# Will this change to a Trainium2 kernel pass its check?

The kernel runs 3 model parts in a row (beit, qwen317, starcoder3) on the 8 cores of one Trainium2 chip. It is written with Tile and Bass and kept as a source tree under src/, which a build step joins into one file. The check builds it, runs it in the instruction-level simulator with the race detector on, and compares the outputs with a reference. The source before the change passes.

## The change

~~~diff
--- a/src/beit/fold.py
+++ b/src/beit/fold.py
@@ -32,6 +32,8 @@
     for j in range(FT):
         mm = nc.matmul(k.bank(3)[0:1, 128:256], b[:, j : j + 1], w[:, 2, j, :], start=j == 0, stop=j == FT - 1)
     mm.then_inc(s["w_b"], 1)
+def value_pe(k):
+    nc, s = k.nc.tensor, k.sem
     nc.wait_ge(s["w_d"], 4)
     nc.matmul(k.bank(2)[:, 0:128], k.sb("b_one")[0:1, :], k.sb("b_vrow")[0:1, :], start=True, stop=True).then_inc(s["w_b"], 1)
 def first_dve(k):
--- a/src/beit/ln1.py
+++ b/src/beit/ln1.py
@@ -76,7 +76,9 @@
             t.then_inc(s["l_tr"], 1)
         if i == 0:
             fold.bias_pe(k)
-            clock.spin(k, 7, 4)
+            clock.spin(k, 2, 4)
+        if i == 4:
+            fold.value_pe(k)
         if i == TILES:
             nc.wait_ge(s["w_d"], 5)
             consts.pe(k, 1)
--- a/src/common/consts.py
+++ b/src/common/consts.py
@@ -8,7 +8,7 @@
 WIDTH = tuple(sum(n for _, n in pack) for pack in PACKS)
 SEMS = ("c_pool", "c_d", "c_v0", "c_v1", "c_v2", "c_p")
 VECS = (7, 8, 9)
-PLACE = ((7, 0), (2, 0), (2, 64))
+PLACE = ((3, 600), (2, 0), (2, 64))
 MASKED = -1e30
 def rows():
     return [("ident", (128, 128), BF), ("flip", (128, 128), BF), ("pick", (128, 16), BF), ("spread", (128, 240), BF), ("ident32", (128, 128), F32), ("ones", (128, 128), BF),
--- a/src/main.py
+++ b/src/main.py
@@ -47,13 +47,13 @@
         k.sem = sems.take(tc, LOCAL, REMOTE)
         used = [n for n in plan.tensors if n not in (*second.FIRST_USED, *third.FIRST_USED)]
         end1, end2, end3 = (k.sem[f"end{n}"] for n in (1, 2, 3))
-        with tc.tile_critical(name="attention", done={(end1, 1): k.memory(used), (end1, 2): [k.y0_all[:, :]]}):
+        with tc.tile_critical(name="attention", done={(end1, 1): k.memory(used)}):
             first.sp(k)
             first.pe(k)
             first.act(k)
             first.dve(k)
             first.pool(k)
-        with tc.tile_critical(name="hidden", done={(end2, 1): k.memory(second.USED), (end2, 2): [k.y1_all[:, :]]}):
+        with tc.tile_critical(name="hidden", done={(end2, 1): k.memory(second.USED), (end2, 2): [k.y0_all[:, :], k.y1_all[:, :]]}):
             second.sp(k)
             second.pe(k)
             second.act(k)
--- a/src/sections/first.py
+++ b/src/sections/first.py
@@ -14,7 +14,7 @@
     k.nc.tensor.wait_ge(k.sem["c_pool"], 4)
     clock.spin(k, 3, 6)
     consts.pe(k, 0)
-    clock.spin(k, 3, 3)
+    clock.spin(k, 2, 3)
     b_ln1.pe(k)
     b_attn.pe(k)
     b_oproj.pe(k)
@@ -127,8 +127,6 @@
     q_qkv.value_pool(k, 1)
     for a in (0, 1):
         q_oproj.empty_pool(k, a)
-    for a in range(5):
-        b_tail.rows_pool(k, a)
     for a in (0, 1):
         q_oproj.norm_pool(k, a)
 def sp(k):
@@ -141,7 +139,4 @@
     for name, count in (("x_p", 4), ("t_a", 9), ("root", counts.ROOT_QMLP + 2), ("x_d", 6), ("h2_in0", 16)):
         k.nc.sync.wait_ge(k.sem[name], count)
     k.nc.sync.nop().then_inc(k.sem["end1"], 1)
-    for name, count in (("y0_in0", 32), ("y0_in1", 48)):
-        k.nc.sync.wait_ge(k.sem[name], count)
-    k.nc.sync.nop().then_inc(k.sem["end1"], 1)
 
--- a/src/sections/second.py
+++ b/src/sections/second.py
@@ -1,3 +1,4 @@
+from src.beit import tail as b_tail
 from src.beit.load import END as BEIT_END
 from src.common import mlp, stream
 from src.qwen import load as q_load
@@ -7,7 +8,7 @@
 from src.star import norm as s_norm
 Q, S = q_mlp.M, s_mlp.M
 FIRST_USED = ("q_recv", "q_y1T", "q_y1", "m_hid", "m_silu", "s_mom", "s_t", "s_h", "s_h_all", "s_wup", "s_wdown", "s_bd", "s_res", "s_part", "s_recv")
-USED = (*FIRST_USED, "ident", "pick", "ones32", "twos32", "eps5", "eps6", "warm", "vecs2", "q_h2_all", "q_wgu", "q_wdown", "q_part", "q_x1T",
+USED = (*FIRST_USED, "b_y0", "ident", "pick", "ones32", "twos32", "eps5", "eps6", "warm", "vecs2", "q_h2_all", "q_wgu", "q_wdown", "q_part", "q_x1T",
         "r_sq", "r_g", "r_tok", "r_rs")
 def pe(k):
     for u in (0, 1, 2):
@@ -65,6 +66,8 @@
     s_norm.norm_dve(k, 1)
     mlp.down_dve(k, S, 0)
 def pool(k):
+    for a in range(5):
+        b_tail.rows_pool(k, a)
     mlp.down_pool(k, Q, 0)
     s_norm.norm_pool(k, 0)
     mlp.down_pool(k, Q, 1)
@@ -80,7 +83,7 @@
     for name, count in (("m_ed", 7), ("m_ea", 7), ("f_p", 6)):
         sp.wait_ge(k.sem[name], count)
     sp.nop().then_inc(k.sem["end2"], 1)
-    for name, count in (("y1_in", 64),):
+    for name, count in (("y0_in0", 32), ("y0_in1", 48), ("y1_in", 64)):
         sp.wait_ge(k.sem[name], count)
     sp.nop().then_inc(k.sem["end2"], 1)
 
~~~

## Review

The diff splits value_pe from bias_pe and issues it at i == 4 in src/beit/ln1.py, so the wait on w_d 4 moves down the tensor engine's stream. This look starts at that hunk: what stands ahead of the moved call?

~~~text
$ cat -n src/beit/ln1.py | sed -n '1,80p'
1	from src.beit import fold, load
2	from src.beit.config import FT, TILES
3	from src.common import clock, consts, stream
4	from src.common.counts import ROOT_LN1, STAT_LN1
5	from src.common.kit import ACT, ADD, MUL, SUB
6	SEMS = ("l_z", "l_st", "l_hn", "l_tr", "l_ev", "l_qk", "l_v", "l_qe", "l_ve")
7	def dve(k):
8	    nc, s = k.nc.vector, k.sem
9	    x, bn, mv = k.sb("b_x"), k.sb("b_bn"), k.sb("b_mv")
10	    for i in range(TILES + 4):
11	        if i < TILES:
12	            stream.landed(k, nc, load.X[i])
13	            for c in range(2):
14	                nc.bn_stats(out=bn[:, i, c, :], in_=x[:, i, c * 512 : (c + 1) * 512]).then_inc(s["l_st"], 1)
15	            nc.wait_ge(s["l_st"], 2 * i + 2)
16	            nc.bn_aggr(out=mv[:, i, :], in_=bn[:, i, :, :]).then_inc(s["stat"], 1)
17	        if i == 0:
18	            fold.first_dve(k)
19	            normalize(k, 0)
20	        if 2 <= i <= TILES:
21	            normalize(k, i - 1)
22	        if i == 3:
23	            fold.bias_dve(k)
24	        if i == 4:
25	            fold.value_dve(k)
26	        if i == TILES + 3:
27	            consts.vecs_dve(k, 1)
28	            consts.vecs_dve(k, 2)
29	        if i >= 4:
30	            n = i - 4
31	            nc.wait_ge(s["l_v"], n + 1)
32	            if n == 0:
33	                nc.wait_ge(s["w_d"], 5)
34	            nc.tensor_tensor(k.sb("b_v")[:, n, :], k.bank(6 + n % 2)[:, 0:128], k.sb("b_bvb")[:], ADD).then_inc(s["l_ve"], 1)
35	def normalize(k, n):
36	    nc, s, rs = k.nc.vector, k.sem, k.sb("b_rs")[:, n : n + 1]
37	    nc.wait_ge(s["root"], ROOT_LN1 + n + 1)
38	    nc.reciprocal(rs, rs).then_inc(s["flip"], 1)
39	    nc.wait_ge(s["flip"], ROOT_LN1 + n + 1)
40	    nc.tensor_scalar(k.sb("b_h")[:, n, :], k.sb("b_x")[:, n, :], k.sb("b_mv")[:, n, 0:1], rs, SUB, MUL).then_inc(s["l_hn"], 1)
41	def zeros_dve(k):
42	    for head in range(2):
43	        other = slice(64 - head * 64, 128 - head * 64)
44	        k.nc.vector.memset(k.sb("b_qT")[other, head, :], 0.0).then_inc(k.sem["l_z"], 1)
45	def act(k):
46	    nc, s, hT = k.nc.scalar, k.sem, k.sb("b_hT")
47	    for i in range(TILES + 3):
48	        if i < TILES:
49	            nc.wait_ge(s["stat"], STAT_LN1 + i + 1)
50	            nc.activation(k.sb("b_rs")[:, i : i + 1], k.sb("b_mv")[:, i, 1:2], ACT.Sqrt, bias=k.sb("eps6")[:]).then_inc(s["root"], 1)
51	        if i == 0:
52	            fold.scale_act(k)
53	        if 2 <= i <= TILES + 1:
54	            n = i - 2
55	            nc.wait_ge(s["l_tr"], n + 1)
56	            nc.activation(hT[:, :, n * 128 : (n + 1) * 128], k.bank_bf(n % 2).rearrange("p (j t) -> p j t", j=FT), ACT.Copy).then_inc(s["l_ev"], 1)
57	        if i >= 3:
58	            n = i - 3
59	            ps, at = k.bank(4 + n % 2), slice(n * 128, (n + 1) * 128)
60	            nc.wait_ge(s["l_qk"], 2 * n + 2)
61	            if n == 0:
62	                nc.wait_ge(s["w_d"], 3)
63	            for head in range(2):
64	                own = slice(head * 64, head * 64 + 64)
65	                nc.activation(k.sb("b_qT")[own, head, at], ps[own, 0:128], ACT.Identity, bias=k.sb("b_q8")[own], scale=0.125).then_inc(s["l_qe"], 1)
66	            nc.activation(k.sb("b_kT")[:, at], ps[:, 128:256], ACT.Identity, bias=k.sb("b_kb")[:]).then_inc(s["l_qe"], 1)
67	def pe(k):
68	    nc, s, h, hT, w = k.nc.tensor, k.sem, k.sb("b_h"), k.sb("b_hT"), k.sb("b_wf")
69	    for i in range(TILES + 1):
70	        if i < TILES:
71	            nc.wait_ge(s["l_hn"], i + 1)
72	            if i >= 2:
73	                nc.wait_ge(s["l_ev"], i - 1)
74	            for j in range(FT):
75	                t = nc.transpose(k.bank_bf(i % 2)[:, j * 128 : (j + 1) * 128], h[:, i, j::FT], k.sb("ident")[:])
76	            t.then_inc(s["l_tr"], 1)
77	        if i == 0:
78	            fold.bias_pe(k)
79	            clock.spin(k, 7, 4)
80	        if i == TILES:
~~~

At i == 4 in pe of src/beit/ln1.py the moved call would follow the transposes for tile 4, behind wait l_hn 5; the dve loop issues bias_dve at i == 3 and value_dve at i == 4. The lines after 80, cut off, were not shown. This look reads them: which PE instructions follow at i == 4, and which banks and waits do they use?

~~~text
$ cat -n src/beit/ln1.py | sed -n '80,130p'
80	        if i == TILES:
81	            nc.wait_ge(s["w_d"], 5)
82	            consts.pe(k, 1)
83	            consts.pe(k, 2)
84	            clock.spin(k, 3, 4)
85	        if i >= 1:
86	            n = i - 1
87	            if n == 0:
88	                nc.wait_ge(s["w_pool"], FT - len(fold.ON_ACT))
89	                nc.wait_ge(s["w_act"], len(fold.ON_ACT))
90	            nc.wait_ge(s["l_ev"], n + 1)
91	            if n >= 2:
92	                nc.wait_ge(s["l_qe"], 3 * (n - 1))
93	                nc.wait_ge(s["l_ve"], n - 1)
94	            at = slice(n * 128, (n + 1) * 128)
95	            for m in range(3):
96	                for j in range(FT):
97	                    wj, hj = w[:, m, j, :], hT[:, j, at]
98	                    out = k.bank(6 + n % 2)[:, 0:128] if m == 2 else k.bank(4 + n % 2)[:, m * 128 : (m + 1) * 128]
99	                    mm = nc.matmul(out, hj if m == 2 else wj, wj if m == 2 else hj, start=j == 0, stop=j == FT - 1)
100	                mm.then_inc(s["l_v" if m == 2 else "l_qk"], 1)
~~~

At i == 4 value_pe now comes before the n == 3 matmuls; those wait on l_qe 6 and l_ve 2, and write banks 5 and 7. dve waits l_v n+1, and n == 0 needs w_d 5. src/beit/fold.py from the diff holds both ends: in which dve step do w_d 4 and w_d 5 arise, and which w_b count does value_dve wait for?

~~~text
$ cat -n src/beit/fold.py | sed -n '1,75p'
1	from src.beit import load
2	from src.beit.config import FT
3	from src.common import consts, stream
4	from src.common.consts import VECS, column
5	from src.common.kit import ACT, ADD, F32, MUL
6	SEMS = ("w_pool", "w_act", "w_b", "w_d")
7	ON_ACT = (1, 3, 5, 7)
8	def ready(k, engine, n=3):
9	    for m in range(n):
10	        stream.landed(k, engine, load.WQKV + m)
11	def scale_pool(k):
12	    nc, s = k.nc.gpsimd, k.sem
13	    nc.wait_ge(s["w_d"], 1)
14	    ready(k, nc)
15	    for j in range(FT):
16	        if j not in ON_ACT:
17	            nc.tensor_scalar(k.sb("b_wf")[:, :, j, :], k.sb("b_wqkv")[:, :, j, :], k.sb("b_g32")[:, j : j + 1], 0.0, MUL, ADD).then_inc(s["w_pool"], 1)
18	def scale_act(k):
19	    nc, s = k.nc.scalar, k.sem
20	    nc.wait_ge(s["w_d"], 1)
21	    ready(k, nc)
22	    for j in ON_ACT:
23	        nc.activation(k.sb("b_wf")[:, :, j, :], k.sb("b_wqkv")[:, :, j, :], ACT.Copy, scale=k.sb("b_g32")[:, j : j + 1]).then_inc(s["w_act"], 1)
24	def bias_pe(k):
25	    nc, s, w, b = k.nc.tensor, k.sem, k.sb("b_wqkv"), k.sb("b_gb")[:, 1, :]
26	    nc.wait_ge(s["w_d"], 1)
27	    ready(k, nc)
28	    for n in range(2):
29	        for j in range(FT):
30	            mm = nc.matmul(k.bank(3)[:, n : n + 1], w[:, n, j, :], b[:, j : j + 1], start=j == 0, stop=j == FT - 1)
31	    mm.then_inc(s["w_b"], 1)
32	    for j in range(FT):
33	        mm = nc.matmul(k.bank(3)[0:1, 128:256], b[:, j : j + 1], w[:, 2, j, :], start=j == 0, stop=j == FT - 1)
34	    mm.then_inc(s["w_b"], 1)
35	    nc.wait_ge(s["w_d"], 4)
36	    nc.matmul(k.bank(2)[:, 0:128], k.sb("b_one")[0:1, :], k.sb("b_vrow")[0:1, :], start=True, stop=True).then_inc(s["w_b"], 1)
37	def first_dve(k):
38	    nc, s = k.nc.vector, k.sem
39	    nc.wait_ge(s["b_ga"], 32)
40	    nc.memset(k.sb("b_one")[0:1, :], 1.0)
41	    nc.tensor_copy(k.sb("b_g32")[:], k.sb("b_gb")[:, 0, :]).then_inc(s["w_d"], 1)
42	def bias_dve(k):
43	    nc, s = k.nc.vector, k.sem
44	    nc.wait_ge(s["w_b"], 2)
45	    consts.vecs_dve(k, 0)
46	    nc.wait_ge(s["c_d"], VECS[0])
47	    nc.tensor_scalar(k.sb("b_q8")[:], k.bank(3)[:, 0:1], column(k, "beit_b_q", 0), 0.125, ADD, MUL).then_inc(s["w_d"], 1)
48	    nc.tensor_scalar(k.sb("b_kb")[:], k.bank(3)[:, 1:2], column(k, "beit_b_k", 0), 0.0, ADD, ADD).then_inc(s["w_d"], 1)
49	    nc.tensor_copy(k.sb("b_vrow")[0:1, :], k.bank(3)[0:1, 128:256]).then_inc(s["w_d"], 1)
50	def value_dve(k):
51	    nc, s = k.nc.vector, k.sem
52	    nc.wait_ge(s["w_b"], 3)
53	    stream.landed(k, nc, load.BV)
54	    nc.tensor_tensor(k.sb("b_bvb")[:], k.bank(2)[:, 0:128], k.sb("b_bv")[:], ADD).then_inc(s["w_d"], 1)
~~~

w_d 5 comes from value_dve after w_b 3, at dve i == 4. PE at i == 4 waits l_hn 5 if TILES exceeds 4, and dve issues normalize(4) at i == 5. Hazards: that cycle; sharing in bank 3 and bank 2; b_y0 and y0_all completion; pool order. What is TILES, and who else increments l_hn or w_b, or reaches the LN1 and fold functions?

~~~text
$ grep -rnE '\bTILES\b.*=|"l_hn"|"w_b"|b_ln1\.|ln1\.(pe|dve)|value_dve|bias_dve|bias_pe' src
src/qwen/config.py:2:TILES, FT, MT = T // 128, D // 128, FF // 128
src/main.py:31:LOCAL = [*stream.names(), *counts.SEMS, *consts.SEMS, *b_load.SEMS, *b_fold.SEMS, *b_ln1.SEMS, *b_attn.SEMS, *b_oproj.SEMS, *b_mlp.SEMS, *b_tail.SEMS,
src/sections/first.py:18:    b_ln1.pe(k)
src/sections/first.py:52:    b_ln1.act(k)
src/sections/first.py:81:    b_ln1.zeros_dve(k)
src/sections/first.py:82:    b_ln1.dve(k)
src/beit/config.py:2:TILES, FT, MT = T // 128, D // 128, FF // 128
src/beit/fold.py:6:SEMS = ("w_pool", "w_act", "w_b", "w_d")
src/beit/fold.py:24:def bias_pe(k):
src/beit/fold.py:31:    mm.then_inc(s["w_b"], 1)
src/beit/fold.py:34:    mm.then_inc(s["w_b"], 1)
src/beit/fold.py:36:    nc.matmul(k.bank(2)[:, 0:128], k.sb("b_one")[0:1, :], k.sb("b_vrow")[0:1, :], start=True, stop=True).then_inc(s["w_b"], 1)
src/beit/fold.py:42:def bias_dve(k):
src/beit/fold.py:44:    nc.wait_ge(s["w_b"], 2)
src/beit/fold.py:50:def value_dve(k):
src/beit/fold.py:52:    nc.wait_ge(s["w_b"], 3)
src/beit/ln1.py:6:SEMS = ("l_z", "l_st", "l_hn", "l_tr", "l_ev", "l_qk", "l_v", "l_qe", "l_ve")
src/beit/ln1.py:23:            fold.bias_dve(k)
src/beit/ln1.py:25:            fold.value_dve(k)
src/beit/ln1.py:40:    nc.tensor_scalar(k.sb("b_h")[:, n, :], k.sb("b_x")[:, n, :], k.sb("b_mv")[:, n, 0:1], rs, SUB, MUL).then_inc(s["l_hn"], 1)
src/beit/ln1.py:71:            nc.wait_ge(s["l_hn"], i + 1)
src/beit/ln1.py:78:            fold.bias_pe(k)
src/star/config.py:2:TILES, FT, MT = T // 128, D // 128, FF // 128
~~~

TILES in src/beit/config.py line 2 is T // 128, so T decides; the grep shows line 40 of src/beit/ln1.py as the one increment of l_hn, and value_pe's matmul as the third w_b increment. This look reads the config, following that line: is T // 128 larger than 4, so that PE waits for l_hn 5 at i == 4?

~~~text
$ cat -n src/beit/config.py | sed -n '1,20p'
1	T, D, HEADS, DH, FF = 640, 1024, 2, 64, 512
2	TILES, FT, MT = T // 128, D // 128, FF // 128
3	EPS = 1e-6
4	OWN = 80
5	ORDER = (3, 4, 0, 1, 2)
6	SLOT = {tile: a for a, tile in enumerate(ORDER)}
7	EARLY = 2
8	EARLY_ROWS = 16 * EARLY
~~~

Yes: T is 640, so TILES is 640 / 128 = 5 and PE at i == 4 waits l_hn 5 before value_pe; normalize(4) stands at dve i == 5, behind value_dve. The diff also moves PLACE[0] to bank 3, 600. What unit is that offset, and what do pe and vecs_dve in src/common/consts.py write, read and wait for?

~~~text
$ cat -n src/common/consts.py | sed -n '1,75p'
1	from concourse import mybir
2	from src.common.kit import ADD, BF, F32, FREE
3	PACKS = (
4	    (("beit_b_q", 1), ("beit_b_k", 1)),
5	    (("beit_g_m", 8), ("beit_b_m", 8), ("beit_b_up", 4), ("beit_b_down", 8), ("beit_ls_m", 8)),
6	    (("qwen317_g_a", 16), ("qwen317_g_m", 16), ("starcoder3_g_m", 24), ("starcoder3_b_m", 24), ("starcoder3_b_up", 6)),
7	)
8	WIDTH = tuple(sum(n for _, n in pack) for pack in PACKS)
9	SEMS = ("c_pool", "c_d", "c_v0", "c_v1", "c_v2", "c_p")
10	VECS = (7, 8, 9)
11	PLACE = ((7, 0), (2, 0), (2, 64))
12	MASKED = -1e30
13	def rows():
14	    return [("ident", (128, 128), BF), ("flip", (128, 128), BF), ("pick", (128, 16), BF), ("spread", (128, 240), BF), ("ident32", (128, 128), F32), ("ones", (128, 128), BF),
15	            *((f"vecs{p}", (128, w), F32) for p, w in enumerate(WIDTH)),
16	            ("mask", (128, 128), BF), ("warm", (128, 8), F32), ("ones32", (128, 1), F32), ("twos32", (128, 1), F32), ("eps6", (128, 1), F32), ("eps5", (128, 1), F32)]
17	def column(k, name, j, n=1):
18	    for p, pack in enumerate(PACKS):
19	        at = 0
20	        for other, count in pack:
21	            if other == name:
22	                return k.sb(f"vecs{p}")[:, at + j : at + j + n]
23	            at += count
24	    raise KeyError(name)
25	def loads(k, engine, p):
26	    at = 0
27	    for name, n in PACKS[p]:
28	        src = k.ins[name][:].rearrange("(j f) -> j f", f=128)
29	        engine.dma_start(out=k.sb(f"vec_rows{p}")[at : at + n, :], in_=src).then_inc(k.sem[f"c_v{p}"], 16)
30	        at += n
31	def pool(k):
32	    nc, s = k.nc.gpsimd, k.sem["c_pool"]
33	    for name in ("ident", "flip", "mask"):
34	        nc.memset(k.sb(name)[:], 0.0).then_inc(s, 1)
35	    differ, least = mybir.AluOpType.not_equal, mybir.AluOpType.is_ge
36	    for n, (name, step, base, op, fill) in enumerate((("ident", -1, 0, differ, 1.0), ("flip", 1, -127, differ, 1.0), ("mask", -1, 0, least, MASKED))):
37	        t = k.sb(name)[:]
38	        nc.wait_ge(s, n + 1)
39	        nc.affine_select(out=t, in_=t, pattern=[[step, 128]], compare_op=op, fill=fill, base=base, channel_multiplier=1).then_inc(s, 1)
40	def dve(k):
41	    nc, s = k.nc.vector, k.sem
42	    for name, value in (("eps6", 1e-6), ("eps5", 1e-5), ("ones", 1.0), ("ones32", 1.0), ("twos32", 2.0), ("spread", 0.0)):
43	        nc.memset(k.sb(name)[:], value).then_inc(s["c_d"], 1)
44	def turned(k, p):
45	    return k.bank_bf(PLACE[p][0])[:, PLACE[p][1] : PLACE[p][1] + WIDTH[p]]
46	def vecs_dve(k, p):
47	    k.nc.vector.wait_ge(k.sem["c_p"], 3 if p else 1)
48	    k.nc.vector.tensor_copy(k.sb(f"vecs{p}")[:], turned(k, p)).then_inc(k.sem["c_d"], 1)
49	def dve_late(k):
50	    nc, s, ident = k.nc.vector, k.sem, k.sb("ident")
51	    nc.wait_ge(s["c_pool"], 4)
52	    nc.tensor_copy(k.sb("ident32")[:], ident[:]).then_inc(s["c_d"], 1)
53	    with k.nc.allow_low_precision("sums of zeros and one 1 are exact"):
54	        nc.tensor_reduce(k.sb("pick")[:], ident[:].rearrange("p (r q) -> p q r", q=16), axis=FREE, op=ADD).then_inc(s["c_d"], 1)
55	    nc.wait_ge(s["c_d"], 11)
56	    nc.tensor_copy(k.sb("spread")[:, 112:128], k.sb("pick")[:]).then_inc(s["c_d"], 1)
57	def pe(k, p):
58	    nc, s, n = k.nc.tensor, k.sem, WIDTH[p]
59	    nc.wait_ge(s["c_pool"], 4)
60	    nc.wait_ge(s[f"c_v{p}"], 16 * len(PACKS[p]))
61	    nc.transpose(turned(k, p), k.sb(f"vec_rows{p}")[0:n, :], k.sb("ident")[0:n, 0:n]).then_inc(s["c_p"], 1)
~~~

turned in src/common/consts.py uses bank_bf, with WIDTH[0] 1 + 1 = 2, so PLACE[0] is columns 600 to 601 of the bank_bf view; bias_pe uses columns 0, 1 and 128 to 255 of bank 3 in the k.bank view. The diff also moves two spins to bank 2: where does spin stand, and how is bank typed?

~~~text
$ grep -rnE 'def (spin|bank|bank_bf|memory)\b|clock\.spin\(k, [237]|warm_ps|psum|y0_all|"b_y0"' src
src/main.py:38:        plan = arena.Arena(nc, slab, base, arena.psum_tensor(nc))
src/main.py:44:        k.y0_all = nc.dram_tensor("y0_all", [640, 1024], BF)
src/main.py:50:        with tc.tile_critical(name="attention", done={(end1, 1): k.memory(used), (end1, 2): [k.y0_all[:, :]]}):
src/main.py:63:        nc.sync.dma_start(out=outs[0][:, :], in_=k.y0_all[:, :])
src/sections/first.py:15:    clock.spin(k, 3, 6)
src/sections/first.py:17:    clock.spin(k, 3, 3)
src/common/clock.py:1:def spin(k, bank, count):
src/common/kit.py:16:    def memory(self, names):
src/common/kit.py:17:        return [*(self.sb(name)[:] for name in names), self.arena.psum[:]]
src/common/kit.py:18:    def bank(self, b, n=1):
src/common/kit.py:19:        return self.arena.psum[:, b * 512 : (b + n) * 512]
src/common/kit.py:20:    def bank_bf(self, b, n=1):
src/common/arena.py:10:    def __init__(self, nc, slab, base, psum):
src/common/arena.py:11:        self.nc, self.slab, self.base, self.psum, self.tensors = nc, slab, base, psum, {}
src/common/arena.py:23:def psum_tensor(nc):
src/common/arena.py:24:    return nc.alloc_psum_tensor("psum_all", [128, 8 * 512], F32)
src/beit/tail.py:19:def bank(k, a):
src/beit/tail.py:68:    nc.activation(k.sb("b_y0")[:, a, :], k.bank_bf(a % 2)[:, 0:128], ACT.Copy).then_inc(s["t_a"], 1)
src/beit/tail.py:71:    out = k.y0_all[ORDER[a] * 128 : ORDER[a] * 128 + 128, :]
src/beit/tail.py:72:    exchange.spread(k, out, k.sb("b_y0")[:, a, :], "R (j q) f -> S (R q) (j f)", f"y0_in{int(a >= EARLY)}", "sent", q=16)
src/beit/mlp.py:13:    clock.spin(k, 3, 10)
src/beit/attn.py:12:    clock.spin(k, 3, 6)
src/beit/plan.py:23:                      ("b_ytmp", (128, 2, 8, 16), F32), ("b_ysq", (128, 2, 128), BF), ("b_y0", (128, 5, 128), BF))
src/beit/ln1.py:79:            clock.spin(k, 7, 4)
src/beit/ln1.py:84:            clock.spin(k, 3, 4)
~~~

The earlier printed diff names clock.spin, called in src/beit/ln1.py lines 79 and 84 and in the hunk of src/sections/first.py. This look reads its body, in src/common/clock.py by the import on line 3 of src/beit/ln1.py: which columns of the bank does it write, and does it wait on or increment any semaphore?

~~~text
$ cat -n src/common/clock.py | sed -n '1,40p'
1	def spin(k, bank, count):
2	    ident = k.sb("ident")[:]
3	    for _ in range(count):
4	        k.nc.tensor.matmul(k.bank(bank), ident, ident.unsqueeze(1).to_broadcast([128, 4, 128]), start=True, stop=True)
~~~

spin writes the full bank it names (4 x 128 columns) and touches no semaphore. k.bank is F32, so bank_bf columns 600 to 601 are F32 column 300, assuming a two-byte view, outside columns 0, 1 and 128 to 255. The diff moves y0_all to the hidden block: in src/main.py, what orders the blocks and the read at line 63?

~~~text
$ cat -n src/main.py | sed -n '25,75p'
25	    spec |= {f"beit_b_{n}": (ALL,) for n in ("q", "k", "v", "up")}
26	    spec |= {"beit_pos_bias": (ALL, None), "beit_w_down": (ALL, None)}
27	    spec |= {f"qwen317_w_{n}": (None, ALL) for n in ("q", "k", "v", "gate", "up")}
28	    spec |= {f"qwen317_w_{n}": (ALL, None) for n in ("o", "down")}
29	    spec |= {"starcoder3_w_up": (None, ALL), "starcoder3_b_up": (ALL,), "starcoder3_w_down": (ALL, None)}
30	    return spec
31	LOCAL = [*stream.names(), *counts.SEMS, *consts.SEMS, *b_load.SEMS, *b_fold.SEMS, *b_ln1.SEMS, *b_attn.SEMS, *b_oproj.SEMS, *b_mlp.SEMS, *b_tail.SEMS,
32	         *q_load.SEMS, *q_qkv.SEMS, *q_attn.SEMS, *q_oproj.SEMS, *mlp.SEMS, *s_norm.SEMS, *s_mlp.SEMS]
33	REMOTE = [*b_attn.REMOTE, *b_oproj.REMOTE, *b_mlp.REMOTE, *b_tail.REMOTE, *q_oproj.REMOTE, *mlp.REMOTE, *s_norm.REMOTE, *s_mlp.REMOTE]
34	def tile_stack_beit_qwen317_starcoder3_kernel(tc, ins, outs):
35	    nc = tc.nc
36	    base = -(-nc.sbuf_base // 32) * 32
37	    with nc.sbuf_tensor([128, arena.SIZE], mybir.dt.uint8) as slab:
38	        plan = arena.Arena(nc, slab, base, arena.psum_tensor(nc))
39	        rows, end = arena.stack(CONSTS, *consts.rows())
40	        assert end <= W1, end
41	        for part in (rows, b_plan.plan(), q_plan.plan(), s_plan.plan()):
42	            plan.place(part)
43	        k = Kit(tc, ins, outs, plan)
44	        k.y0_all = nc.dram_tensor("y0_all", [640, 1024], BF)
45	        k.y1_all = nc.dram_tensor("y1_all", [256, 2048], BF)
46	        k.y2_all = nc.dram_tensor("y2_all", [256, 3072], BF)
47	        k.sem = sems.take(tc, LOCAL, REMOTE)
48	        used = [n for n in plan.tensors if n not in (*second.FIRST_USED, *third.FIRST_USED)]
49	        end1, end2, end3 = (k.sem[f"end{n}"] for n in (1, 2, 3))
50	        with tc.tile_critical(name="attention", done={(end1, 1): k.memory(used), (end1, 2): [k.y0_all[:, :]]}):
51	            first.sp(k)
52	            first.pe(k)
53	            first.act(k)
54	            first.dve(k)
55	            first.pool(k)
56	        with tc.tile_critical(name="hidden", done={(end2, 1): k.memory(second.USED), (end2, 2): [k.y1_all[:, :]]}):
57	            second.sp(k)
58	            second.pe(k)
59	            second.act(k)
60	            second.dve(k)
61	            second.pool(k)
62	        nc.sync.dma_start(out=outs[1][:, :], in_=k.y1_all[:, :])
63	        nc.sync.dma_start(out=outs[0][:, :], in_=k.y0_all[:, :])
64	        with tc.tile_critical(name="last", done={(end3, 1): [*k.memory(third.USED), k.y2_all[:, :]]}):
65	            third.sp(k)
66	            third.pe(k)
67	            third.act(k)
68	            third.dve(k)
69	            third.pool(k)
70	        nc.sync.dma_start(out=outs[2][:, :], in_=k.y2_all[:, :])
~~~

The grep showed src/beit/tail.py line 72 sending b_y0 through exchange.spread, and the diff moves rows_pool across blocks. This look reads that function: which waits precede the sends, and on which semaphores do the sends complete?

~~~text
$ cat -n src/beit/tail.py | sed -n '55,80p'
55	def square_pool(k, a):
56	    k.nc.gpsimd.wait_ge(k.sem["t_a"], a + 3)
57	    exchange.spread(k, k.sb("q_ss_all")[:, a : a + 1], k.sb("q_ss")[:, a : a + 1], "R q c -> S (R q) c", f"ss_in{a}", "y_sent")
58	def rows_pe(k, a):
59	    nc, s = k.nc.tensor, k.sem
60	    nc.wait_ge(s["t_d"], 2 * a + 2)
61	    nc.wait_ge(s["q_un"], 2)
62	    if a >= 2:
63	        nc.wait_ge(s["t_a"], a + 3)
64	    nc.transpose(k.bank_bf(a % 2)[:, 0:128], k.sb("b_y0T")[:, a, :], k.sb("ident")[:]).then_inc(s["t_p"], 1)
65	def rows_act(k, a):
66	    nc, s = k.nc.scalar, k.sem
67	    nc.wait_ge(s["t_p"], a + 8)
68	    nc.activation(k.sb("b_y0")[:, a, :], k.bank_bf(a % 2)[:, 0:128], ACT.Copy).then_inc(s["t_a"], 1)
69	def rows_pool(k, a):
70	    k.nc.gpsimd.wait_ge(k.sem["t_a"], a + 5)
71	    out = k.y0_all[ORDER[a] * 128 : ORDER[a] * 128 + 128, :]
72	    exchange.spread(k, out, k.sb("b_y0")[:, a, :], "R (j q) f -> S (R q) (j f)", f"y0_in{int(a >= EARLY)}", "sent", q=16)
~~~

b_y0 is listed at src/beit/plan.py line 23 in the grep, among tensors that may share bytes with others. The diff keeps it used in the hidden block. This look reads that plan: where does b_y0 lie?

~~~text
$ cat -n src/beit/plan.py | sed -n '1,45p'
1	from src.common.arena import stack
2	from src.common.kit import BF, F32
3	from src.common.layout import ACTS, TAIL, W1
4	def plan():
5	    weights, _ = stack(W1, ("b_toep", (128, 2, 1152), BF), ("b_wqkv", (128, 3, 8, 128), BF), ("b_wo", (128, 8, 1024), BF),
6	                       ("b_wup", (128, 8, 512), BF), ("b_wdown", (128, 4, 1024), BF))
7	    folded, _ = stack(W1 + 35_328, ("b_wf", (128, 3, 8, 128), BF), ("b_bvb", (128, 128), F32), ("b_vrow", (1, 128), F32), ("b_one", (1, 128), F32),
8	                      ("b_kb", (128, 1), F32))
9	    weights2, _ = stack(ACTS + 40_960, ("b_p", (128, 3, 640), BF))
10	    packs, _ = stack(ACTS + 55_296, ("vec_rows0", (128, 128), BF), ("vec_rows1", (128, 128), BF), ("vec_rows2", (128, 128), BF))
11	    first, _ = stack(ACTS, ("b_x", (128, 5, 1024), BF), ("b_hT", (128, 8, 640), BF))
12	    attn, end = stack(ACTS + 20_480, ("b_qT", (128, 2, 640), BF), ("b_kT", (128, 640), BF), ("b_v", (128, 5, 128), BF),
13	                      ("b_pT", (128, 2, 640), BF), ("b_mix", (128, 5, 128), BF), ("b_gb", (128, 2, 8), BF), ("b_g32", (128, 8), F32))
14	    assert end <= ACTS + 30_720
15	    ring, _ = stack(ACTS + 30_720, ("b_h", (128, 5, 1024), BF))
16	    mlp, _ = stack(ACTS, ("b_h2T_all", (128, 8, 8, 80), BF), ("b_recv", (128, 5, 1024), BF), ("b_part", (128, 5, 1024), BF),
17	                   ("b_hidT", (128, 4, 640), BF), ("b_h2", (80, 1024), BF), ("b_h2T", (128, 8, 80), BF))
18	    keep, end = stack(ACTS + 40_960, ("b_x1", (80, 1024), F32), ("b_xb", (80, 1024), F32), ("b_bo", (80, 1024), BF),
19	                      ("b_lsa", (80, 1024), BF), ("b_mixo", (80, 1024), BF), ("b_mixT", (128, 8, 80), BF), ("b_bv", (128, 128), BF),
20	                      ("b_xown", (80, 1024), BF), ("b_bn", (128, 5, 2, 6), F32), ("b_mv", (128, 5, 2), F32), ("b_rs", (128, 5), F32),
21	                      ("b_nmax", (128, 10), F32), ("b_sum", (128, 10), F32), ("b_rec", (128, 10), F32), ("b_q8", (128, 1), F32),
22	                      ("b_bdl", (128, 8), F32), ("b_lsmT", (128, 8), F32), ("b_xbT", (128, 5, 8, 16), F32), ("b_y0T", (128, 5, 128), BF),
23	                      ("b_ytmp", (128, 2, 8, 16), F32), ("b_ysq", (128, 2, 128), BF), ("b_y0", (128, 5, 128), BF))
24	    assert end <= TAIL, end - ACTS
25	    return weights + weights2 + packs + folded + first + attn + ring + mlp + keep
~~~

src/main.py has the read of y0_all at line 63 after the hidden block; rows_pool waits t_a a + 5 and sends on y0_in0, y0_in1; b_y0 sits in the keep stack at ACTS + 40_960. The hunk in src/sections/first.py removed rows_pool: what stands around it on pool, and does the dve order put b_ln1.dve in one unbroken place?

~~~text
$ cat -n src/sections/first.py | sed -n '78,147p'
78	        q_oproj.rows_act(k, a)
79	def dve(k):
80	    consts.dve(k)
81	    b_ln1.zeros_dve(k)
82	    b_ln1.dve(k)
83	    consts.dve_late(k)
84	    b_load.small_dve(k)
85	    b_attn.dve(k)
86	    b_oproj.dve(k)
87	    for a in range(5):
88	        b_mlp.down_dve(k, a)
89	        if a in (2, 3):
90	            b_tail.reduce_dve(k, a - 2)
91	            b_tail.gain_dve(k, a - 2)
92	    q_qkv.order_dve(k, 0)
93	    q_qkv.order_dve(k, 1)
94	    q_qkv.root_dve(k, 0)
95	    q_qkv.root_dve(k, 1)
96	    q_qkv.rotate_dve(k, 0)
97	    for a in (2, 3, 4):
98	        b_tail.reduce_dve(k, a)
99	    q_attn.turn_dve(k, 0)
100	    q_attn.soft_dve(k, 0)
101	    q_qkv.rotate_dve(k, 1)
102	    q_attn.norm_dve(k, 0)
103	    q_attn.weights_dve(k, 0)
104	    q_attn.turn_dve(k, 1)
105	    q_attn.soft_dve(k, 1)
106	    q_oproj.empty_dve(k, 0)
107	    q_attn.norm_dve(k, 1)
108	    q_attn.weights_dve(k, 1)
109	    q_oproj.empty_dve(k, 1)
110	    for a in (0, 1):
111	        q_oproj.rows_dve(k, a)
112	        q_oproj.norm_dve(k, a)
113	def pool(k):
114	    consts.pool(k)
115	    b_fold.scale_pool(k)
116	    b_oproj.residual_pool(k)
117	    b_attn.pool(k)
118	    b_oproj.pool(k)
119	    q_load.tables_pool(k)
120	    for a in range(5):
121	        b_mlp.down_pool(k, a)
122	        if a in (2, 3):
123	            b_tail.early_pool(k, a - 2)
124	        if a in (3, 4):
125	            b_tail.square_pool(k, a - 3)
126	    q_qkv.value_pool(k, 0)
127	    q_qkv.value_pool(k, 1)
128	    for a in (0, 1):
129	        q_oproj.empty_pool(k, a)
130	    for a in range(5):
131	        b_tail.rows_pool(k, a)
132	    for a in (0, 1):
133	        q_oproj.norm_pool(k, a)
134	def sp(k):
135	    stream.issue(k, b_load.first_loads(k), 0)
136	    consts.loads(k, k.nc.sync, 1)
137	    consts.loads(k, k.nc.sync, 2)
138	    stream.issue(k, b_load.loads(k, k.nc.sync.partition_id()), b_load.SMALL)
139	    q_load.small_sp(k)
140	    stream.issue(k, q_load.loads(k), b_load.END)
141	    for name, count in (("x_p", 4), ("t_a", 9), ("root", counts.ROOT_QMLP + 2), ("x_d", 6), ("h2_in0", 16)):
142	        k.nc.sync.wait_ge(k.sem[name], count)
143	    k.nc.sync.nop().then_inc(k.sem["end1"], 1)
144	    for name, count in (("y0_in0", 32), ("y0_in1", 48)):
145	        k.nc.sync.wait_ge(k.sem[name], count)
146	    k.nc.sync.nop().then_inc(k.sem["end1"], 1)
~~~

The last lines showed b_ln1.dve at line 82 of src/sections/first.py as one call on dve, with rows_pool at lines 130-131 between empty_pool and norm_pool. The cycle is closed on printed lines: PE waits l_hn 5 before value_pe, while dve issues normalize(4) after value_dve, which waits w_b 3. The moved y0 sends lie later and their peers and counts were not fully read. Does the check end in a deadlock?

## Verdict

1. The change moves value_pe, the third w_b increment, from PE i == 0 to i == 4 in src/beit/ln1.py, moves PLACE[0] and two spins, and moves the y0 sends into the hidden block.
2. Before, bias_pe raised w_b to 3 at i == 0. It waited w_d 4, from fold.py lines 41 and 47-49, which dve reaches at i == 3 with tiles 0 to 2 normalized.
3. Now PE at i == 4 first waits l_hn 5 (ln1.py line 71), since TILES is 640 / 128 = 5. The one l_hn increment is line 40, one per normalize. Dve runs normalize(0) at i == 0 and normalize(i - 1) for 2 <= i <= TILES, so the fifth comes at i == 5. Dve at i == 4 runs value_dve, which waits w_b 3 (fold.py line 52). PE cannot issue value_pe and dve cannot reach normalize(4). PE meets an earlier stop, though: at i == 3, with n == 2, it waits l_ve 1 (ln1.py line 93), which dve first raises at i == 4, behind value_dve.
4. Bank 3: bank_bf columns 600 to 601, likely F32 column 300, miss bias_pe's columns 0, 1 and 128 to 255. The second full-bank spin in first.py moves to bank 2, so no overwrite was found before the cycle.
5. Bank 2: the spins precede value_pe on PE, and line 81 waits w_d 5 before the vector transposes, so this is closed.
6. y0: rows_pool waits t_a, and the output read follows the hidden block. The sharing of b_y0 and the exchange queues were not fully read and stay open, but lie after the cycle.

Forecast: deadlock.

## The check

~~~text
tile_stack_beit_qwen317_starcoder3.py: 36 modules, 1639 lines
E   concourse.bass_interp.DeadlockException: Deadlock detected!
Core 0 deadlocked waiting for Sem134 (l_ve), sem=0 is_ge 5 in I-1781
Core 0 deadlocked waiting for Sem124 (w_b), sem=2 is_ge 3 in I-1473
Core 0 deadlocked waiting for Sem134 (l_ve), sem=0 is_ge 1 in I-463
Core 0 deadlocked waiting for Sem131 (l_qk), sem=4 is_ge 6 in I-1226
Core 0 deadlocked waiting for Sem133 (l_qe), sem=6 is_ge 15 in I-260
(cores stuck: [0, 1, 2, 3, 4, 5, 6, 7]; every core's waits and its program are in check.log)
1 failed
~~~

## Finding the cause

The run stopped in a deadlock, as forecast, but one wait is l_ve >= 1 in I-463. By line 93 of src/beit/ln1.py that is n == 2, or i == 3, before value_pe at i == 4, so the l_hn 5 wait may not be where PE stopped. Which engine owns each stopped instruction, and what does check.log show of l_hn?

~~~text
$ grep -rnE 'I-(463|1473|1226|260|1781)\b|l_hn' check.log
17: Core 0 deadlocked waiting for Sem134 (l_ve), sem=0 is_ge 5 in instruction I-1781
18: Core 0 deadlocked waiting for Sem124 (w_b), sem=2 is_ge 3 in instruction I-1473
19: Core 0 deadlocked waiting for Sem134 (l_ve), sem=0 is_ge 1 in instruction I-463
20: Core 0 deadlocked waiting for Sem131 (l_qk), sem=4 is_ge 6 in instruction I-1226
21: Core 0 deadlocked waiting for Sem133 (l_qe), sem=6 is_ge 15 in instruction I-260
90: I-488:  PE EventSemaphore wait:S[l_hn]>=5  layer=timed_kernel
834: I-1481: DVE TensorScalarPtr wait:S[flip]>=5 out=[dt.bfloat16@timed_kernel/b_h_133_set+4096:[[5120, 128], [1, 1024]]] in=[dt.bfloat16@timed_kernel/b_x_124_set+4096:[[5120, 128], [1, 1024]], dt.float32@timed_kernel/b_mv_149_set+8:[[10, 128], [1, 1]], dt.float32@timed_kernel/b_rs_150_set+4:[[5, 128], [1, 1]]] op0=Alu
2219: Core 3 deadlocked waiting for Sem134 (l_ve), sem=0 is_ge 5 in instruction I-1781
2220: Core 3 deadlocked waiting for Sem124 (w_b), sem=2 is_ge 3 in instruction I-1473
2221: Core 3 deadlocked waiting for Sem134 (l_ve), sem=0 is_ge 1 in instruction I-463
2222: Core 3 deadlocked waiting for Sem131 (l_qk), sem=4 is_ge 6 in instruction I-1226
2223: Core 3 deadlocked waiting for Sem133 (l_qe), sem=6 is_ge 15 in instruction I-260
2292: I-488:  PE EventSemaphore wait:S[l_hn]>=5  layer=timed_kernel
3036: I-1481: DVE TensorScalarPtr wait:S[flip]>=5 out=[dt.bfloat16@timed_kernel/b_h_133_set+4096:[[5120, 128], [1, 1024]]] in=[dt.bfloat16@timed_kernel/b_x_124_set+4096:[[5120, 128], [1, 1024]], dt.float32@timed_kernel/b_mv_149_set+8:[[10, 128], [1, 1]], dt.float32@timed_kernel/b_rs_150_set+4:[[5, 128], [1, 1]]] op0=Al
3101: Core 1 deadlocked waiting for Sem134 (l_ve), sem=0 is_ge 5 in instruction I-1781
3102: Core 1 deadlocked waiting for Sem124 (w_b), sem=2 is_ge 3 in instruction I-1473
3103: Core 1 deadlocked waiting for Sem134 (l_ve), sem=0 is_ge 1 in instruction I-463
3104: Core 1 deadlocked waiting for Sem131 (l_qk), sem=4 is_ge 6 in instruction I-1226
3105: Core 1 deadlocked waiting for Sem133 (l_qe), sem=6 is_ge 15 in instruction I-260
3144: Core 5 deadlocked waiting for Sem134 (l_ve), sem=0 is_ge 5 in instruction I-1781
3145: Core 5 deadlocked waiting for Sem124 (w_b), sem=2 is_ge 3 in instruction I-1473
3146: Core 5 deadlocked waiting for Sem134 (l_ve), sem=0 is_ge 1 in instruction I-463
3147: Core 5 deadlocked waiting for Sem131 (l_qk), sem=4 is_ge 6 in instruction I-1226
3148: Core 5 deadlocked waiting for Sem133 (l_qe), sem=6 is_ge 15 in instruction I-260
3187: Core 7 deadlocked waiting for Sem134 (l_ve), sem=0 is_ge 5 in instruction I-1781
3188: Core 7 deadlocked waiting for Sem124 (w_b), sem=2 is_ge 3 in instruction I-1473
3189: Core 7 deadlocked waiting for Sem134 (l_ve), sem=0 is_ge 1 in instruction I-463
3190: Core 7 deadlocked waiting for Sem131 (l_qk), sem=4 is_ge 6 in instruction I-1226
3191: Core 7 deadlocked waiting for Sem133 (l_qe), sem=6 is_ge 15 in instruction I-260
(96 lines in all)
~~~

The source gives the owners: l_ve >= 1 (I-463) is PE's wait at ln1.py line 93, w_b >= 3 (I-1473) is dve's at fold.py line 52, l_qk >= 6 (I-1226) is act's at ln1.py line 60. PE therefore stopped at i == 3, before the l_hn >= 5 wait of I-488; that later wait could not be met either. Does the check pass with value_pe at i == 3, ahead of the n == 2 matmuls?

Line 31-34 of dve in src/beit/ln1.py raises l_ve first at i == 4, after value_dve, which waits w_b 3 (line 52 of the printed src/beit/fold.py). PE at i == 3 has n == 2 and waits l_ve 1 before it can reach i == 4, where the change put value_pe, the third w_b increment. Behind that stands a second obstacle, l_hn 5 at PE i == 4, raised by dve at i == 5. The changed line is "if i == 4" before value_pe. At i == 3 PE needs l_hn 4, which dve raises at i == 4 ahead of value_dve, and w_d 4, which bias_dve raises at dve i == 3.

~~~diff
--- a/src/beit/ln1.py
+++ b/src/beit/ln1.py
@@ -77,7 +77,7 @@
         if i == 0:
             fold.bias_pe(k)
             clock.spin(k, 2, 4)
-        if i == 4:
+        if i == 3:
             fold.value_pe(k)
         if i == TILES:
             nc.wait_ge(s["w_d"], 5)
~~~

The LN1 cycle should disappear: value_pe is issued before the l_ve 1 wait, with w_d 4 raised by bias_dve. The check likely passes; the moved y0 sends in the hidden block were not read in full and remain the likeliest place for a further failure.

~~~text
tile_stack_beit_qwen317_starcoder3.py: 36 modules, 1639 lines
Relative error of output 0 in the simulator: 3.366e-03
Relative error of output 1 in the simulator: 4.791e-03
Relative error of output 2 in the simulator: 5.373e-03
1 passed
~~~

## Why

In src/beit/ln1.py the change put value_pe, whose matmul makes the third w_b increment, at PE i == 4. PE at i == 3 has n == 2 and there waits for l_ve 1 (line 93). On dve the first l_ve increment stands behind value_dve, which waits for w_b 3 (src/beit/fold.py line 52), so each engine waits for the other. The deadlock message bears this out: l_ve is at 0 where >= 1 is awaited (I-463), and w_b is at 2 where >= 3 is awaited (I-1473). Changing i == 4 to i == 3, with the rest of the change in place, made the check pass; this also put value_pe ahead of the later l_hn 5 wait.

In these runs the third w_b matmul held when issued ahead of PE's first l_ve wait, and deadlocked when placed behind it.

Read before the verdict: src/beit/ln1.py:1-80, src/beit/ln1.py:80-130, src/beit/fold.py:1-75, src/beit/config.py:1-20, src/common/consts.py:1-75, src/common/clock.py:1-40, src/main.py:25-75, src/beit/tail.py:55-80, src/beit/plan.py:1-45, src/sections/first.py:78-147.
